# Will this change to a Trainium2 kernel pass its check?

The kernel runs 3 model parts in a row (ast, owsm, falcon3) on the 8 cores of one Trainium2 chip. It is written with Tile and Bass and kept as a source tree under src/, which a build step joins into one file. The check builds it, runs it in the instruction-level simulator with the race detector on, and compares the outputs with a reference. The source before the change passes.

## The change

~~~diff
--- a/src/ast/attend.py
+++ b/src/ast/attend.py
@@ -22,7 +22,9 @@
         out, mixed, root = sent(a)[part(h)[0], :, h // 2, :], mixed.rearrange("p (c t) -> p c t", c=8), root.rearrange("p (c t) -> p c t", c=8)
         done.append(s.dve.step(nc.vector.tensor_tensor(out, mixed, root, ALU.mult)))
         return done[-1]
-    Pipeline(s, tiles, part, finish).run({1: lambda: s.pe.wait(*project.values(s, l, relayed))})
+    values = project.Values(s, l, relayed)
+    values.part(0)
+    Pipeline(s, tiles, lambda t: t % 2 == 1, part, finish).run({1: lambda: values.part(1), 2: lambda: values.part(2), 3: values.ready})
     arrived, free = s.exchange.scatter(f"scatter_a{l}", got(a), sent(a), "R p s b t -> s p b (R t)", [done[-1]])
     s.free.give("send", free)
     return arrived
--- a/src/ast/config.py
+++ b/src/ast/config.py
@@ -1,8 +1,8 @@
 LAYERS, D, KT, FF = 2, 768, 6, 3072
 Q, HALF = 320, 40
 Q_TILES = ((0, 107), (107, 107), (214, 106))
-LOADS = [("a0up4", "a1qkv"), ("a1up5", "in3")]
+LOADS = [("a0down1", "a1up4"), ("in2", "out1")]
 EXCHANGES = ["gather_a0", "scatter_a0", "gather_a1", "scatter_a1", "y0"]
 TURN_BANKS, OUT_BANKS, BACK_BANKS, UP_BANKS, BIAS_BANK, WARM_BANK = (4, 5), (0, 1), (4, 5), (2, 3, 6, 7), 7, 6
-WARM_NORM, WARM_GATHER, WARM_SCATTER, WARM_FEED = 12, (8, 12), 8, 7
+WARM_NORM, WARM_GATHER, WARM_SCATTER, WARM_FEED = 10, (3, 2), 7, 6
 
--- a/src/ast/project.py
+++ b/src/ast/project.py
@@ -55,21 +55,26 @@
         src = a["hall"][:, 4 * i:4 * i + 4].rearrange("p c (k t) -> p k c t", k=KT)
         mark = s.pool.step(nc.gpsimd.tensor_copy(a["hallk"][:].rearrange("p k (c t) -> p k c t", c=C)[:, :, 4 * i:4 * i + 4], src))
     return mark
-def values(s, l, relayed):
-    nc, a, pe, w = s.nc, s.a, s.pe, s.stream.get(f"a{l}qkv")
-    pe.wait(relayed)
-    marks = []
-    for i, (b, n) in enumerate(((6, 2), (7, 2), (6, 1))):
+class Values:
+    def __init__(self, s, l, relayed):
+        self.s, self.l, self.relayed, self.marks = s, l, relayed, []
+    def part(self, i):
+        s, nc, a, pe = self.s, self.s.nc, self.s.a, self.s.pe
+        b, n, w = (6, 7, 6)[i], (2, 2, 1)[i], s.stream.get(f"a{self.l}qkv")
+        pe.wait(self.relayed)
         s.free.take(pe, of=[b])
         for j in range(n):
             t, out = 128 * (2 * i + j), a.bank(b, 384)[:, 192 * j:192 * j + 192]
             nc.tensor.matmul(out, a["ident"][:, 0:1].broadcast_to([128, 128]), a["vrow"][:], start=True, stop=False)
             for k in range(KT):
                 mm = nc.tensor.matmul(out, a["hallk"][:, k, t:t + 128], w[:, k, 384:576], start=False, stop=k == KT - 1)
+        used = pe.step(mm)
         line, copy = ((s.act, nc.scalar.copy), (s.dve, nc.vector.tensor_copy), (s.act, nc.scalar.copy))[i]
-        line.wait(pe.step(mm))
-        marks.append(line.step(copy(a["v"][:, 2 * i:2 * i + n, :].rearrange("p j c -> p (j c)"), a.bank(b, 192 * n))))
-        s.free.give(b, marks[-1])
-    s.stream.done(f"a{l}qkv", pe.last())
-    return marks
+        line.wait(used)
+        self.marks.append(line.step(copy(a["v"][:, 2 * i:2 * i + n, :].rearrange("p j c -> p (j c)"), a.bank(b, 192 * n))))
+        s.free.give(b, self.marks[-1])
+        if i == 2:
+            s.stream.done(f"a{self.l}qkv", used)
+    def ready(self):
+        self.s.pe.wait(*self.marks)
 
--- a/src/common/attention.py
+++ b/src/common/attention.py
@@ -5,7 +5,8 @@
     def __init__(self, q, k, v, nq, group, mix, root, ready, bias=None):
         self.q, self.k, self.v, self.nq, self.group, self.mix, self.root, self.ready, self.bias = q, k, v, nq, group, mix, root, ready, bias
 class Pipeline:
-    def __init__(self, s, tiles, part, finish):
+    def __init__(self, s, tiles, on_dve, part, finish):
+        self.on_dve, self.open = on_dve, []
         self.s, self.nc, self.tiles, self.part, self.finish = s, s.nc, tiles, part, finish
         self.top, self.exp, self.root, self.turned, self.copied, self.mixed = ([None] * len(tiles) for _ in range(6))
     def small(self, t, kind):
@@ -42,7 +43,7 @@
         self.turned[t] = s.pe.step(mm)
         s.dve.wait(self.exp[t])
         self.root[t] = s.dve.step(nc.vector.reciprocal(s.a["roots"][0:n, t:t + 1], self.small(t, 1)))
-        line = s.dve if t % 3 == 2 else s.act
+        line = s.dve if self.on_dve(t) else s.act
         line.wait(self.turned[t], *([self.mixed[t - 2]] if t >= 2 else []))
         copy = nc.scalar.copy if line is s.act else nc.vector.tensor_copy
         self.copied[t] = line.step(copy(s.a["probt"][:, t % 2, :, 0:n], out))
@@ -62,10 +63,8 @@
             mm = nc.tensor.matmul(s.a.bank(b, 512)[:, at:at + x.nq], x.v(j), s.a["probt"][:, t % 2, j, 0:x.nq], start=j == 0, stop=j == 4)
         self.mixed[t] = s.pe.step(mm)
         if t + 1 == len(self.tiles) or self.tiles[t + 1].group != x.group:
-            done = self.close(x, self.mixed[t], rooted if len(banks) == 2 else self.mixed[t])
-            for b in banks:
-                s.free.give(b, done)
-    def close(self, x, mixed, rooted):
+            self.open.append((x, self.mixed[t], rooted if len(banks) == 2 else self.mixed[t], banks))
+    def close(self, x, mixed, rooted, banks):
         s, g = self.s, x.group
         rows, n = self.part(g)
         b, at = x.root
@@ -74,17 +73,20 @@
         s.free.take(s.act, of=[("rootb", g % 2)])
         s.dve.wait(s.act.step(self.nc.scalar.copy(root, s.a.bank(b, 512)[rows, at + x.nq - n:at + x.nq])), mixed)
         done = self.finish(g, s.a.bank(x.mix[0], n)[rows], root)
-        s.free.give(("rootb", g % 2), done)
-        return done
+        for name in (("rootb", g % 2), *banks):
+            s.free.give(name, done)
     def run(self, hooks):
         n = len(self.tiles)
         for t in range(n + 3):
             if t < n:
                 self.scores(t)
+            while self.open:
+                self.close(*self.open.pop())
             if t in hooks:
                 hooks[t]()
             if 0 <= t - 2 < n:
                 self.turn(t - 2)
             if 0 <= t - 3 < n:
                 self.mix(t - 3)
+        self.close(*self.open.pop())
 
--- a/src/owsm/attend.py
+++ b/src/owsm/attend.py
@@ -18,7 +18,8 @@
     def finish(g, mixed, root):
         t = 1 + 128 * (g % 5)
         return s.dve.step(nc.vector.tensor_tensor(a["mixn"][part(g)[0], t:t + 128], mixed, root, ALU.mult))
-    Pipeline(s, tiles, part, finish).run({1: lambda: s.pe.wait(*project.values(s, relayed))} | hooks)
+    values = project.Values(s, relayed)
+    Pipeline(s, tiles, lambda t: t % 3 != 0, part, finish).run({0: lambda: values.part(0), 1: lambda: values.part(1), 3: values.ready} | hooks)
     m = a["mixn"][:]
     windows = bass.AP(tensor=m.tensor, offset=m.offset, ap=[list(m.ap[0]), [T, 8], [1, WIN]])
     recv = a["recv"][:].rearrange("p (r t) -> p r t", r=8)[:, :, 0:WIN]
--- a/src/owsm/config.py
+++ b/src/owsm/config.py
@@ -1,11 +1,11 @@
 D, KT, XT = 1024, 8, 6
 TAPS, MERGE_TAPS = 5, 3
 WIN, EDGE = 82, 3
-LOADS = ("oqkv", "merge1", "up1")
+LOADS = ("mdown2", "fdown3")
 EXCHANGES = ["gather_o", "edges", "scatter_o"]
 TURN_BANKS, UNIT_BANKS, GATE_BANKS, UNIT_TURN_BANKS, BIAS_BANK = (4, 5), (2, 3), (0, 1), (6, 7), 7
 CONV_BANKS, LOC_BANKS, ATT_BANKS, MERGE_BANKS = (0, 1), (2, 3), (4, 5), ((6, 7), (0, 1))
 FLIP_BANKS = (2, 3)
 SUM_BANKS, BACK_BANKS, UP_BANKS, WARM_BANK = (2, 3), (4, 5), (0, 1, 6, 7), 4
-WARM_NORM, WARM_MLP = 12, 7
+WARM_NORM, WARM_MLP = 9, 6
 
--- a/src/owsm/layer.py
+++ b/src/owsm/layer.py
@@ -1,9 +1,8 @@
 from src.owsm import attend, edges, local, merge, mlp, norm, output, project, unit
 from src.owsm.config import LOADS
 def attention(s, after, clean, y0):
-    s.stream.allow(LOADS[0], *after)
     got, hloc = norm.run(s, after)
-    s.stream.allow(LOADS[1], got)
+    s.stream.allow(LOADS[0], got)
     x_ready = norm.residual(s, after)
     folded, biases = project.prepare(s)
     cleared = project.clear(s)
@@ -17,7 +16,7 @@
     s.dve.wait(clean, s.toeplitz)
     extended = []
     arrived = attend.run(s, ready, relayed, {6: lambda: extended.append(edges.extend(s, edges_got))})
-    s.stream.allow(LOADS[2], arrived)
+    s.stream.allow(LOADS[1], arrived)
     y0.arrive()
     return arrived, extended[0], x_ready
 def branches(s, arrived, extended, x_ready, taps):
--- a/src/owsm/plan.py
+++ b/src/owsm/plan.py
@@ -9,7 +9,7 @@
     return [Piece(f"{name}{i}", [128, 4, 1024], [(ALL, src[:, i])]) for i in order]
 def pieces(ins):
     qkv = [((ALL, i), ins["owsm_w_" + n][:, :].rearrange("(k p) n -> p k n", p=128)) for i, n in enumerate("qkv")]
-    return (by_columns(ins, "in", "in", (2, 3, 0, 1)) + [Piece("oqkv", [128, 3, 8, 128], qkv)] + by_columns(ins, "out", "out", range(2))
+    return ([Piece("oqkv", [128, 3, 8, 128], qkv)] + by_columns(ins, "in", "in", (2, 3, 0, 1)) + by_columns(ins, "out", "out", range(2))
             + by_columns(ins, "oo", "o", range(2)) + by_rows(ins, "merge", "merge", (2, 3, 0, 1)) + by_columns(ins, "mup", "mup", range(4))
             + by_rows(ins, "mdown", "mdown", range(4)))
 def rows(ins):
--- a/src/owsm/project.py
+++ b/src/owsm/project.py
@@ -51,20 +51,25 @@
         src = a["hall"][:, 4 * i:4 * i + 4].rearrange("p c (k t) -> p k c t", k=XT)
         mark = s.pool.step(nc.gpsimd.tensor_copy(a["hallk"][:].rearrange("p k (c t) -> p k c t", c=C)[:, :, 4 * i:4 * i + 4], src))
     return mark
-def values(s, relayed):
-    nc, a, pe, w = s.nc, s.a, s.pe, s.stream.get("oqkv")
-    pe.wait(relayed)
-    marks = []
-    for b, j0, n in ((6, 0, 4), (7, 4, 1)):
+class Values:
+    def __init__(self, s, relayed):
+        self.s, self.relayed, self.marks = s, relayed, []
+    def part(self, i):
+        s, nc, a, pe = self.s, self.s.nc, self.s.a, self.s.pe
+        (b, j0, n), w = ((6, 0, 4), (7, 4, 1))[i], s.stream.get("oqkv")
+        pe.wait(self.relayed)
         s.free.take(pe, of=[b])
         for j in range(n):
             t, out = 128 * (j0 + j), a.bank(b, 512)[:, 128 * j:128 * j + 128]
             nc.tensor.matmul(out, a["ident"][:, 0:1].broadcast_to([128, 128]), a["vrow"][:, 0:128], start=True, stop=False)
             for k in range(XT):
                 mm = nc.tensor.matmul(out, a["hallk"][:, k, t:t + 128], w[:, V, k, :], start=False, stop=k == XT - 1)
-        s.act.wait(pe.step(mm))
-        marks.append(s.act.step(nc.scalar.copy(a["v"][:, j0:j0 + n, 0:128], a.bank(b, 128 * n).rearrange("p (j f) -> p j f", j=n))))
-        s.free.give(b, marks[-1])
-    s.stream.done("oqkv", pe.last())
-    return marks
+        used = pe.step(mm)
+        s.act.wait(used)
+        self.marks.append(s.act.step(nc.scalar.copy(a["v"][:, j0:j0 + n, 0:128], a.bank(b, 128 * n).rearrange("p (j f) -> p j f", j=n))))
+        s.free.give(b, self.marks[-1])
+        if i == 1:
+            s.stream.done("oqkv", used)
+    def ready(self):
+        self.s.pe.wait(*self.marks)
 
--- a/src/schedule.py
+++ b/src/schedule.py
@@ -72,7 +72,6 @@
             mark = owsm_layer.branches(s, *marks, made)
         with section(s, "hidden", [y1.done()]):
             got = falcon_norm.send(s, mark)
-            s.stream.allow("fdown3", got)
             y1.send([got])
             res = down.residual(s, y1.rows, y1.got)
             hid = hidden.run(s, falcon_norm.gain(s, got))
~~~

## Review

The diff changes both LOADS tables, drops two s.stream.allow calls and moves the oqkv piece ahead of in2. This look asks where allow, done and get of the stream are defined, and which lines of src/ call them or read LOADS.

~~~text
$ grep -rnE 'stream\.(allow|done|get|extend|start)|LOADS|def (allow|done|get)\b|class Stream|Stream\(' src
src/schedule.py:30:    def done(self):
src/schedule.py:65:        s.stream = Stream(tc, s.sp, s.pe, a.touch, pieces)
src/schedule.py:75:            s.stream.allow("fdown3", got)
src/common/stream.py:8:class Stream:
src/common/stream.py:21:    def allow(self, last, *marks):
src/common/stream.py:34:    def get(self, name, *lines):
src/common/stream.py:38:    def done(self, name, mark):
src/common/setup.py:12:    s.stream.allow("a0qkv")
src/owsm/config.py:4:LOADS = ("oqkv", "merge1", "up1")
src/owsm/output.py:11:        w = s.stream.get(f"oo{i}")
src/owsm/output.py:13:        s.stream.done(f"oo{i}", mark)
src/owsm/layer.py:2:from src.owsm.config import LOADS
src/owsm/layer.py:4:    s.stream.allow(LOADS[0], *after)
src/owsm/layer.py:6:    s.stream.allow(LOADS[1], got)
src/owsm/layer.py:20:    s.stream.allow(LOADS[2], arrived)
src/owsm/mlp.py:35:        w = s.stream.get(f"mup{i}")
src/owsm/mlp.py:37:        s.stream.done(f"mup{i}", mark)
src/owsm/project.py:8:    nc, v, w = s.nc, s.dve, s.stream.get("oqkv", s.pe, s.dve)
src/owsm/project.py:26:    nc, a, pe, w = s.nc, s.a, s.pe, s.stream.get("oqkv")
src/owsm/project.py:55:    nc, a, pe, w = s.nc, s.a, s.pe, s.stream.get("oqkv")
src/owsm/project.py:68:    s.stream.done("oqkv", pe.last())
src/owsm/unit.py:11:        w = s.stream.get(f"in{2 + i}")
src/owsm/unit.py:17:        s.stream.done(f"in{2 + i}", mark)
src/owsm/unit.py:22:        w = s.stream.get(f"in{i}")
src/owsm/unit.py:25:        s.stream.done(f"in{i}", mark)
src/owsm/merge.py:31:        w, rhs = s.stream.get(f"{weights}{k // 4}"), lhs[:, k, :]
src/owsm/merge.py:35:                s.stream.done(f"{weights}{k // 4}", s.pe.step(mm))
src/owsm/merge.py:39:    s.stream.done(f"{weights}{order[-1] // 4}", product.mark)
src/owsm/local.py:21:        w = s.stream.get(f"out{i}")
src/owsm/local.py:25:        s.stream.done(f"out{i}", mark)
src/ast/config.py:4:LOADS = [("a0up4", "a1qkv"), ("a1up5", "in3")]
src/ast/output.py:7:    wa, wb = s.stream.get(f"a{l}oA"), s.stream.get(f"a{l}oB")
src/ast/output.py:14:    s.stream.done(f"a{l}oB", product.mark)
src/ast/layer.py:2:from src.ast.config import LOADS
src/ast/layer.py:5:    s.stream.allow(LOADS[l][0], got)
src/ast/layer.py:10:    s.stream.allow(LOADS[l][1], arrived)
src/ast/feed.py:21:            return s.stream.get(f"a{l}up{m // 4}")[:, k, 128 * (m % 4):128 * (m % 4) + 128]
src/ast/feed.py:23:        s.stream.done(f"a{l}up{(TILES * i + TILES) // 4 - 1}", mark)
src/ast/feed.py:31:        w, rhs = s.stream.get(f"a{l}down{k // 4}"), a["hidt"][:, k, :]
src/ast/feed.py:37:                s.stream.done(f"a{l}down{k // 4}", s.pe.step(mm))
(48 lines in all)
~~~

The grep placed Stream in src/common/stream.py (allow at line 21, get at 34, done at 38). This look asks how pieces are placed, what releases their space, and what each load waits for, since the diff reorders oqkv and moves the gates.

~~~text
$ cat -n src/common/stream.py | sed -n '1,60p'
1	from src.common import arena
2	from src.common.order import Loads
3	LANES = 3
4	class Piece:
5	    def __init__(self, name, shape, parts):
6	        self.name, self.shape, self.parts = name, shape, parts
7	        self.bytes = arena.size(shape, arena.BF)
8	class Stream:
9	    def __init__(self, tc, sp, pe, touch, pieces):
10	        self.nc, self.sp, self.pe, self.touch, self.pieces = tc.nc, sp, pe, touch, pieces
11	        self.lanes = [Loads(tc, f"lane{i}") for i in range(LANES)]
12	        self.index = {p.name: i for i, p in enumerate(pieces)}
13	        self.next, self.limit, self.gates, self.used, self.tile, self.landed = 0, 0, {}, [], {}, {}
14	        at, live = arena.RING, []
15	        for i, p in enumerate(pieces):
16	            if at + p.bytes > arena.END:
17	                at = arena.RING
18	            p.at, at = at, at + p.bytes
19	            p.need = max((j + 1 for j, q in live if q.at < p.at + p.bytes and p.at < q.at + q.bytes), default=0)
20	            live = [(j, q) for j, q in live if j >= p.need] + [(i, p)]
21	    def allow(self, last, *marks):
22	        self.gates[self.limit] = marks
23	        self.limit = self.index[last] + 1
24	        self.run()
25	    def run(self):
26	        while self.next < self.limit and self.pieces[self.next].need <= len(self.used):
27	            p, lane = self.pieces[self.next], self.lanes[self.next % LANES]
28	            self.sp.wait(lane.all(), *self.gates.pop(self.next, ()), *self.used[p.need - 1:p.need] if p.need else ())
29	            t = self.tile[p.name] = self.touch(self.nc.alloc_sbuf_tensor_at("w_" + p.name, p.shape, arena.BF, offset=p.at))
30	            for where, src in p.parts:
31	                lane.start(self.nc.sync.dma_start(out=t[where], in_=src))
32	            self.landed[p.name] = lane.all()
33	            self.next += 1
34	    def get(self, name, *lines):
35	        for line in lines or (self.pe,):
36	            line.wait(self.landed[name])
37	        return self.touch(self.tile[name])
38	    def done(self, name, mark):
39	        self.used += [mark] * (self.index[name] + 1 - len(self.used))
40	        self.run()
~~~

Stream fills used up to the finished piece's index with one mark, so finishing a later piece frees earlier ones; load gates sit on SP before the loads. The hunk of src/owsm/layer.py drops an allow there. This look asks whether the in pieces are consumed before or after oqkv in the owsm layer.

~~~text
$ cat -n src/owsm/layer.py | sed -n '1,50p'
1	from src.owsm import attend, edges, local, merge, mlp, norm, output, project, unit
2	from src.owsm.config import LOADS
3	def attention(s, after, clean, y0):
4	    s.stream.allow(LOADS[0], *after)
5	    got, hloc = norm.run(s, after)
6	    s.stream.allow(LOADS[1], got)
7	    x_ready = norm.residual(s, after)
8	    folded, biases = project.prepare(s)
9	    cleared = project.clear(s)
10	    unit_marks, gate = unit.project(s, hloc)
11	    centred = unit.centre(s, unit_marks)
12	    ready = project.keys_and_queries(s, got, folded, biases, cleared)
13	    relayed = project.relay(s, got)
14	    own = unit.turn(s, centred)
15	    edges_got = edges.gather(s, [*own, gate], clean)
16	    y0.send(after)
17	    s.dve.wait(clean, s.toeplitz)
18	    extended = []
19	    arrived = attend.run(s, ready, relayed, {6: lambda: extended.append(edges.extend(s, edges_got))})
20	    s.stream.allow(LOADS[2], arrived)
21	    y0.arrive()
22	    return arrived, extended[0], x_ready
23	def branches(s, arrived, extended, x_ready, taps):
24	    loc = local.run(s, extended, taps)
25	    att = output.run(s, arrived)
26	    return mlp.run(s, merge.run(s, att, loc, x_ready))
~~~

Stream.done at src/common/stream.py:38-40 releases all pieces with a lower index. The grep placed in2+i and in{i} at src/owsm/unit.py:11-25. This look asks at which points of the unit the four in pieces are fetched and finished, and with which PE marks.

~~~text
$ cat -n src/owsm/unit.py | sed -n '1,50p'
1	from concourse import mybir
2	from src.common import hidden, norm
3	from src.common.arena import T
4	from src.owsm.config import EDGE, GATE_BANKS, KT, UNIT_BANKS, UNIT_TURN_BANKS
5	ALU, ACT = mybir.AluOpType, mybir.ActivationFunctionType
6	def project(s, hloc):
7	    nc, a = s.nc, s.a
8	    s.pe.wait(*hloc)
9	    unit, gate = [], []
10	    for i, b in enumerate(UNIT_BANKS):
11	        w = s.stream.get(f"in{2 + i}")
12	        s.free.take(s.pe, of=[b])
13	        nc.tensor.matmul(a.bank(b, 512)[0:T], s.rows.pick("b_in", T, 1024), s.rows.row("b_in", 1024 + 512 * i, 512), start=True, stop=False)
14	        for k in range(KT):
15	            mm = nc.tensor.matmul(a.bank(b, 512)[0:T], a["hloc"][:, k, :], w[:, k, :], start=False, stop=k == KT - 1)
16	        mark = s.pe.step(mm)
17	        s.stream.done(f"in{2 + i}", mark)
18	        s.act.wait(mark)
19	        unit.append(s.act.step(nc.scalar.activation(a["u32"][0:T, 512 * i:512 * i + 512], a.bank(b, 512)[0:T], ACT.Gelu_apprx_tanh)))
20	        s.free.give(b, unit[-1])
21	    for i, b in enumerate(GATE_BANKS):
22	        w = s.stream.get(f"in{i}")
23	        hidden.open_bank(s, b, "b_in", 512 * i, 4, lambda lo: s.rows.pick("b_in", T, lo))
24	        mark = s.pe.step(hidden.add_tiles(s, b, 4, lambda k, m: w[:, k, 128 * m:128 * m + 128], [a["hloc"][:, k, :] for k in range(KT)]))
25	        s.stream.done(f"in{i}", mark)
26	        s.act.wait(mark)
27	        gate.append(s.act.step(nc.scalar.activation(a["aext"][:, 4 * i:4 * i + 4, 1:T + 1], a.bank(b, 320).rearrange("p (m t) -> p m t", m=4), ACT.Gelu_apprx_tanh)))
28	        s.free.give(b, gate[-1])
29	    s.table("natural_log_exp")
30	    return unit, gate[-1]
31	def centre(s, unit):
32	    u = s.a["u32"][0:T]
33	    root = norm.moments(s, [u[:, 0:512], u[:, 512:1024]], unit)
34	    return norm.centre(s, u, 1024, root)
35	def turn(s, marks):
36	    nc, a, done = s.nc, s.a, [None, None]
37	    for i, (ps, mark) in enumerate(norm.turn(s, UNIT_TURN_BANKS, KT, marks)):
38	        line = (s.dve, s.act)[i]
39	        line.wait(mark)
40	        for k in range(4):
41	            out, g, b = a["uext"][:, 4 * i + k, EDGE:EDGE + T], s.cols[1].col("g_s", 4 * i + k), s.cols[1].col("b_s", 4 * i + k)
42	            if i == 0:
43	                done[i] = s.dve.step(nc.vector.tensor_scalar(out, ps[:, k, :], g, b, ALU.mult, ALU.add))
44	            else:
45	                done[i] = s.act.step(nc.scalar.activation(out, ps[:, k, :], ACT.Identity, bias=b, scale=g))
46	        s.free.give(UNIT_TURN_BANKS[i], done[i])
47	    return done
~~~

The diff splits values in src/owsm/project.py, whose lines 8, 26 and 55 fetch oqkv by the grep. This look asks which other reads of oqkv exist before values, and whether their engine is PE, DVE or another, because the release mark of the piece must cover each of them.

~~~text
$ cat -n src/owsm/project.py | sed -n '1,70p'
1	from concourse import mybir
2	from src.common import fold
3	from src.common.arena import C, T
4	from src.owsm.config import BIAS_BANK, KT, XT
5	ALU, ACT = mybir.AluOpType, mybir.ActivationFunctionType
6	Q, K, V = range(3)
7	def prepare(s):
8	    nc, v, w = s.nc, s.dve, s.stream.get("oqkv", s.pe, s.dve)
9	    norm_bias = [s.cols[1].col16("b_a", k) for k in range(KT)]
10	    _, biases = fold.bias_columns(s, BIAS_BANK, 0, [(f"b_{n}", 0, [w[:, i, k, :] for k in range(KT)], norm_bias) for i, n in enumerate("qk")], [])
11	    used, row = fold.value_row(s, BIAS_BANK, "b_v", [w[:, V, k, :] for k in range(KT)], norm_bias)
12	    s.pe.wait(row)
13	    by_tile = w[:].rearrange("p n k f -> p k n f")
14	    v.wait(fold.gains(s, by_tile, by_tile, [s.cols[1].col("g_a", k) for k in range(KT)], [used]))
15	    return v.step(nc.vector.tensor_tensor(by_tile[:, 0:KT - XT], by_tile[:, 0:KT - XT], by_tile[:, XT:KT], ALU.add)), biases
16	def clear(s):
17	    g = s.pool
18	    s.free.take(g, of=["send"])
19	    g.step(s.nc.gpsimd.memset(s.a["mixn"][:], 0.0))
20	    for h in range(2):
21	        g.wait(g.last())
22	        g.step(s.nc.gpsimd.memset(s.a["qt"][64 - 64 * h:128 - 64 * h, h, :], 0.0))
23	    g.wait(g.last())
24	    return g.last()
25	def keys_and_queries(s, got, folded, biases, cleared):
26	    nc, a, pe, w = s.nc, s.a, s.pe, s.stream.get("oqkv")
27	    hall = a["hall"][:].rearrange("p c (k t) -> p c k t", k=XT)
28	    pe.wait(folded, got)
29	    done = {}
30	    for n, banks in ((K, (0, 1)), (Q, (2, 3))):
31	        for i, b in enumerate(banks):
32	            s.free.take(pe, of=[b])
33	            for k in range(XT):
34	                mm = nc.tensor.matmul(a.bank(b, 320), w[:, n, k, :], hall[:, 4 * i:4 * i + 4, k, :], start=k == 0, stop=k == XT - 1)
35	        done[n] = pe.step(mm)
36	    s.act.wait(done[K], biases)
37	    out = a["kt"][:, 0, :].rearrange("p (i c) -> p i c", i=2)
38	    keys = s.act.step(nc.scalar.activation(out, a.bank(0, 320, 2), ACT.Identity, bias=a["biases"][:, K:K + 1]))
39	    s.dve.wait(done[Q], biases, cleared)
40	    for h in range(2):
41	        r = slice(64 * h, 64 * h + 64)
42	        out = a["qt"][r, h, :].rearrange("p (i c) -> p i c", i=2)
43	        queries = s.dve.step(nc.vector.tensor_scalar(out, a.bank(2, 320, 2)[r], a["biases"][r, Q:Q + 1], 0.125, ALU.add, ALU.mult))
44	    for b in range(4):
45	        s.free.give(b, keys if b < 2 else queries)
46	    return keys, queries
47	def relay(s, got):
48	    nc, a = s.nc, s.a
49	    s.pool.wait(got)
50	    for i in range(2):
51	        src = a["hall"][:, 4 * i:4 * i + 4].rearrange("p c (k t) -> p k c t", k=XT)
52	        mark = s.pool.step(nc.gpsimd.tensor_copy(a["hallk"][:].rearrange("p k (c t) -> p k c t", c=C)[:, :, 4 * i:4 * i + 4], src))
53	    return mark
54	def values(s, relayed):
55	    nc, a, pe, w = s.nc, s.a, s.pe, s.stream.get("oqkv")
56	    pe.wait(relayed)
57	    marks = []
58	    for b, j0, n in ((6, 0, 4), (7, 4, 1)):
59	        s.free.take(pe, of=[b])
60	        for j in range(n):
61	            t, out = 128 * (j0 + j), a.bank(b, 512)[:, 128 * j:128 * j + 128]
62	            nc.tensor.matmul(out, a["ident"][:, 0:1].broadcast_to([128, 128]), a["vrow"][:, 0:128], start=True, stop=False)
63	            for k in range(XT):
64	                mm = nc.tensor.matmul(out, a["hallk"][:, k, t:t + 128], w[:, V, k, :], start=False, stop=k == XT - 1)
65	        s.act.wait(pe.step(mm))
66	        marks.append(s.act.step(nc.scalar.copy(a["v"][:, j0:j0 + n, 0:128], a.bank(b, 128 * n).rearrange("p (j f) -> p j f", j=n))))
67	        s.free.give(b, marks[-1])
68	    s.stream.done("oqkv", pe.last())
69	    return marks
~~~

The read lines show unit.project (layer.py:10) finishing in2 to in1 before keys_and_queries (line 12) and values read oqkv; with oqkv now earlier, line 39 of the stream would mark it used by in2's mark. This look asks for RING, END and the assembly of all pieces.

~~~text
$ grep -rnE 'Piece\(|RING|END\b|\.pieces|pieces\(|by_columns|by_rows|^def size|BF\b.*=|END =' src
src/schedule.py:64:        pieces = ast_plan.pieces(ins) + owsm_plan.pieces(ins) + falcon_plan.pieces(ins)
src/common/arena.py:2:BF, F32 = mybir.dt.bfloat16, mybir.dt.float32
src/common/arena.py:3:BASE, END = 16512, 229344
src/common/arena.py:5:def size(shape, dtype):
src/common/arena.py:22:ATTEND, ATTEND_END = plan([
src/common/arena.py:25:OWSM, OWSM_END = plan([
src/common/arena.py:29:], ATTEND_END)
src/common/arena.py:34:    plan([("fall", [P, C, 8 * T], BF), ("fh", [P, 16, 96], BF), ("fsilu", [P, 2, 384], F32), ("fhid", [P, 8, 96], BF)], ATTEND["hallk"][0]),
src/common/arena.py:37:RING = OWSM_END
src/common/arena.py:38:PLAN = FIXED | ATTEND | OWSM
src/common/arena.py:41:assert FIXED["hidt"][0] + size([P, 1280], F32) <= AT and OVER[-2][1] <= ATTEND_END and OVER[-1][1] <= OWSM_END
src/common/arena.py:45:        self.slab = self.nc.alloc_sbuf_tensor("arena", [P, (END - self.nc.sbuf_base) // 2 - 64], BF)
src/common/stream.py:10:        self.nc, self.sp, self.pe, self.touch, self.pieces = tc.nc, sp, pe, touch, pieces
src/common/stream.py:14:        at, live = arena.RING, []
src/common/stream.py:16:            if at + p.bytes > arena.END:
src/common/stream.py:17:                at = arena.RING
src/common/stream.py:26:        while self.next < self.limit and self.pieces[self.next].need <= len(self.used):
src/common/stream.py:27:            p, lane = self.pieces[self.next], self.lanes[self.next % LANES]
src/common/stream.py:29:            t = self.tile[p.name] = self.touch(self.nc.alloc_sbuf_tensor_at("w_" + p.name, p.shape, arena.BF, offset=p.at))
src/owsm/plan.py:4:def by_columns(ins, name, key, order):
src/owsm/plan.py:6:    return [Piece(f"{name}{i}", [128, 8, 512], [(ALL, src[:, :, 512 * i:512 * i + 512])]) for i in order]
src/owsm/plan.py:7:def by_rows(ins, name, key, order):
src/owsm/plan.py:9:    return [Piece(f"{name}{i}", [128, 4, 1024], [(ALL, src[:, i])]) for i in order]
src/owsm/plan.py:10:def pieces(ins):
src/owsm/plan.py:12:    return (by_columns(ins, "in", "in", (2, 3, 0, 1)) + [Piece("oqkv", [128, 3, 8, 128], qkv)] + by_columns(ins, "out", "out", range(2))
src/owsm/plan.py:13:            + by_columns(ins, "oo", "o", range(2)) + by_rows(ins, "merge", "merge", (2, 3, 0, 1)) + by_columns(ins, "mup", "mup", range(4))
src/owsm/plan.py:14:            + by_rows(ins, "mdown", "mdown", range(4)))
src/ast/plan.py:4:def pieces(ins):
src/ast/plan.py:8:        out.append(Piece(f"a{l}qkv", [128, KT, 576], parts))
src/ast/plan.py:10:        out.append(Piece(f"a{l}oA", [128, 4, D], [(ALL, wo[0:128])]))
src/ast/plan.py:11:        out.append(Piece(f"a{l}oB", [128, 4, D], [(slice(64, 128), wo[128:192])]))
src/ast/plan.py:13:        out += [Piece(f"a{l}up{i}", [128, KT, 512], [(ALL, up[:, :, 512 * i:512 * i + 512])]) for i in range(6)]
src/ast/plan.py:15:        out += [Piece(f"a{l}down{i}", [128, 4, D], [(ALL, down[:, i])]) for i in range(6)]
src/falcon3/plan.py:3:def pieces(ins):
src/falcon3/plan.py:8:            out.append(Piece(f"{n}{i}", [128, 16, 256], [(ALL, src[:, :, 256 * i:256 * i + 256])]))
src/falcon3/plan.py:10:    return out + [Piece(f"fdown{i}", [128, 2, 2048], [(ALL, src[:, i])]) for i in range(4)]
~~~

The grep gave the piece shapes of the ast and owsm plans, END = 229344, and RING as OWSM_END from src/common/arena.py, without its value. This look asks which arena entries and sizes give OWSM_END, so that the ring addresses of oqkv and of later pieces can be worked out.

~~~text
$ cat -n src/common/arena.py | sed -n '1,60p'
1	from concourse import mybir
2	BF, F32 = mybir.dt.bfloat16, mybir.dt.float32
3	BASE, END = 16512, 229344
4	P, T, C = 128, 80, 8
5	def size(shape, dtype):
6	    n = 1
7	    for d in shape[1:]:
8	        n *= d
9	    return -(-n * (2 if dtype == BF else 4) // 32) * 32
10	def plan(entries, at):
11	    out = {}
12	    for name, shape, dtype in entries:
13	        out[name] = (at, shape, dtype)
14	        at += size(shape, dtype)
15	    return out, at
16	FIXED, AT = plan([
17	    ("ident", [P, P], BF), ("flip", [P, P], BF), ("cols", [P, 384], F32), ("cols16", [P, 32], BF), ("rows", [P, 1024], BF), ("qrows", [P, 640], BF),
18	    ("stats", [P, 64], F32), ("small", [P, 64], F32), ("roots", [P, 16], BF), ("rootb", [P, 2, 320], BF), ("biases", [P, 16], F32), ("x", [P, 1024], F32), ("y_bf", [P, 1024], BF),
19	    ("xhat", [P, 1024], BF), ("xmine", [P, 8 * T], BF), ("hmine", [P, 8, T], BF), ("yt", [P, 8, T], BF), ("hall", [P, C, 6 * T], BF), ("send", [P, 672], BF),
20	    ("recv", [P, C * 84], BF), ("vrow", [P, 192], BF), ("hidt", [P, 24, T], BF), ("spare", [P, 640], BF),
21	], BASE)
22	ATTEND, ATTEND_END = plan([
23	    ("hallk", [P, 6, C * T], BF), ("qt", [P, 2, 640], BF), ("kt", [P, 2, 640], BF), ("v", [P, 5, 192], BF), ("prob", [P, 3, 640], BF), ("probt", [P, 2, 5, P], BF),
24	], AT)
25	OWSM, OWSM_END = plan([
26	    ("hloc", [P, 8, T], BF), ("aext", [P, 8, 82], BF), ("uext", [P, 8, 86], BF), ("edge", [P, 2, 40], BF), ("edges", [P, 10, 2, 40], BF),
27	    ("valid", [P, 96], BF), ("pick", [P, 2, 96], BF), ("gated", [P, 8, 82], BF), ("pair", [P, 16, 82], BF), ("merged", [P, 16, T], BF),
28	    ("taps", [P, 40, P], BF), ("mtaps", [P, 48, P], BF),
29	], ATTEND_END)
30	OVER = [
31	    plan([("raw", [P, 2, P], F32)], FIXED["hidt"][0]), plan([("u32", [P, 1024], F32)], FIXED["hidt"][0]), plan([("biased", [P, 2, 640], F32)], FIXED["hidt"][0]),
32	    plan([("mixn", [P, 672], BF)], FIXED["send"][0]), plan([("toeplitz", [P, 2, 1152], BF)], OWSM["pair"][0]), plan([("hankel", [P, 2, 1152], BF)], OWSM["mtaps"][0] + 7680),
33	    plan([("stage", [P, 3, P], BF)], OWSM["gated"][0]),
34	    plan([("fall", [P, C, 8 * T], BF), ("fh", [P, 16, 96], BF), ("fsilu", [P, 2, 384], F32), ("fhid", [P, 8, 96], BF)], ATTEND["hallk"][0]),
35	    plan([("fpart", [P, 2048], BF), ("fgot", [P, C, 256], BF), ("fres", [P, 256], BF), ("ffin", [P, 256], BF), ("fout", [P, C, 256], BF)], OWSM["taps"][0]),
36	]
37	RING = OWSM_END
38	PLAN = FIXED | ATTEND | OWSM
39	for over, _ in OVER:
40	    PLAN = PLAN | over
41	assert FIXED["hidt"][0] + size([P, 1280], F32) <= AT and OVER[-2][1] <= ATTEND_END and OVER[-1][1] <= OWSM_END
42	class Arena:
43	    def __init__(self, tc):
44	        self.nc = tc.nc
45	        self.slab = self.nc.alloc_sbuf_tensor("arena", [P, (END - self.nc.sbuf_base) // 2 - 64], BF)
46	        self.psum = self.nc.alloc_psum_tensor("banks", [P, 8, 512], F32)
47	        self.t = {name: self.nc.alloc_sbuf_tensor_at(name, shape, dtype, offset=at) for name, (at, shape, dtype) in PLAN.items()}
48	        self.touched = {}
49	    def __getitem__(self, name):
50	        return self.touch(self.t[name])
51	    def touch(self, tensor):
52	        return self.touched.setdefault(tensor.name, tensor)
53	    def bank(self, b, width, n=1):
54	        return self.psum[:, b:b + n, 0:width] if n > 1 else self.psum[:, b, 0:width]
55	    def bank_bf(self, b, width):
56	        return self.psum[:, b, 0:width // 2].bitcast(BF)
~~~

arena.py gives RING = OWSM_END = 72864 + 35328 = 108192. From there oqkv lies at ring offsets 67584 to 73728 and mup1 at 65536 to 73728, need 31, within the mdown2 limit. This look asks how lib/concourse places and polices overlapping tensors.

~~~text
$ grep -rnE 'def alloc_sbuf_tensor_at|[Rr]ace|stale|overlap.*(tensor|alloc)|uninit|unwritten|owner' lib/concourse
(library or docs, not printed)
~~~

Overwriting oqkv through mup1 is one hazard; others are the postponed close, bank gives and values hooks in Pipeline. This look asks, in src/common/attention.py from the diff, which banks and tiles scores, turn, mix and close take and give, and in which order.

~~~text
$ cat -n src/common/attention.py | sed -n '1,80p'
1	from concourse import mybir
2	ALU, ACT, AX = mybir.AluOpType, mybir.ActivationFunctionType, mybir.AxisListType
3	SCORES, TURN, MIX = ((0, 1), (2, 3)), (4, 5), (6, 7)
4	class Tile:
5	    def __init__(self, q, k, v, nq, group, mix, root, ready, bias=None):
6	        self.q, self.k, self.v, self.nq, self.group, self.mix, self.root, self.ready, self.bias = q, k, v, nq, group, mix, root, ready, bias
7	class Pipeline:
8	    def __init__(self, s, tiles, part, finish):
9	        self.s, self.nc, self.tiles, self.part, self.finish = s, s.nc, tiles, part, finish
10	        self.top, self.exp, self.root, self.turned, self.copied, self.mixed = ([None] * len(tiles) for _ in range(6))
11	    def small(self, t, kind):
12	        n = self.tiles[t].nq
13	        return self.s.a["small"][0:n, 3 * t + kind:3 * t + kind + 1]
14	    def prob(self, t):
15	        return self.s.a["prob"][0:self.tiles[t].nq, t % 3]
16	    def scores(self, t):
17	        s, nc, x = self.s, self.nc, self.tiles[t]
18	        s.pe.wait(*x.ready)
19	        s.free.take(s.pe, of=SCORES[t % 2])
20	        out = s.a.bank(SCORES[t % 2][0], 320, 2)[0:x.nq]
21	        for i in range(2):
22	            mm = nc.tensor.matmul(out[:, i, :], x.q, x.k[:, 320 * i:320 * i + 320], start=True, stop=True)
23	        s.dve.wait(s.pe.step(mm), *([self.exp[t - 2]] if x.bias is not None and t >= 2 else []))
24	        if x.bias is None:
25	            src, sign = out, 1.0
26	            self.top[t] = s.dve.step(nc.vector.tensor_reduce(self.small(t, 0), out, AX.XY, ALU.max, negate=True))
27	        else:
28	            src, sign = s.a["biased"][0:x.nq, t % 2, :].rearrange("q (i r) -> q i r", i=2), -1.0
29	            bias = x.bias.rearrange("q (i r) -> q i r", i=2)
30	            self.top[t] = s.dve.step(nc.vector.tensor_tensor_reduce(src, out, bias, -1.0, 3.0e38, ALU.add, ALU.min, self.small(t, 0)))
31	        s.act.wait(self.top[t], *([self.turned[t - 3]] if t >= 3 else []))
32	        self.exp[t] = s.act.step(nc.scalar.activation(self.prob(t).rearrange("q (i r) -> q i r", i=2), src, ACT.Exp, bias=self.small(t, 0), scale=sign, accum_out=self.small(t, 1)))
33	        for b in SCORES[t % 2]:
34	            s.free.give(b, self.exp[t] if x.bias is None else self.top[t])
35	    def turn(self, t):
36	        s, nc, n, b = self.s, self.nc, self.tiles[t].nq, TURN[t % 2]
37	        s.pe.wait(self.exp[t])
38	        s.free.take(s.pe, of=[b])
39	        out = s.a.bank_bf(b, 640).rearrange("p (j q) -> p j q", j=5)[:, :, 0:n]
40	        for j in range(5):
41	            mm = nc.tensor.transpose(out[:, j, :], self.prob(t)[:, 128 * j:128 * j + 128], s.a["ident"][0:n, 0:n])
42	        self.turned[t] = s.pe.step(mm)
43	        s.dve.wait(self.exp[t])
44	        self.root[t] = s.dve.step(nc.vector.reciprocal(s.a["roots"][0:n, t:t + 1], self.small(t, 1)))
45	        line = s.dve if t % 3 == 2 else s.act
46	        line.wait(self.turned[t], *([self.mixed[t - 2]] if t >= 2 else []))
47	        copy = nc.scalar.copy if line is s.act else nc.vector.tensor_copy
48	        self.copied[t] = line.step(copy(s.a["probt"][:, t % 2, :, 0:n], out))
49	        s.free.give(b, self.copied[t])
50	    def mix(self, t):
51	        s, nc, x = self.s, self.nc, self.tiles[t]
52	        banks = sorted({x.mix[0], x.root[0]})
53	        if t == 0 or self.tiles[t - 1].group != x.group:
54	            s.free.take(s.pe, of=banks)
55	        s.pe.wait(self.root[t])
56	        b, at = x.root
57	        mm = nc.tensor.matmul(s.a.bank(b, 512)[:, at:at + x.nq], s.a["roots"][0:x.nq, t:t + 1].broadcast_to([x.nq, 128]), s.a["ident"][0:x.nq, 0:x.nq], start=True, stop=True)
58	        rooted = s.pe.step(mm)
59	        s.pe.wait(self.copied[t])
60	        b, at = x.mix
61	        for j in range(5):
62	            mm = nc.tensor.matmul(s.a.bank(b, 512)[:, at:at + x.nq], x.v(j), s.a["probt"][:, t % 2, j, 0:x.nq], start=j == 0, stop=j == 4)
63	        self.mixed[t] = s.pe.step(mm)
64	        if t + 1 == len(self.tiles) or self.tiles[t + 1].group != x.group:
65	            done = self.close(x, self.mixed[t], rooted if len(banks) == 2 else self.mixed[t])
66	            for b in banks:
67	                s.free.give(b, done)
68	    def close(self, x, mixed, rooted):
69	        s, g = self.s, x.group
70	        rows, n = self.part(g)
71	        b, at = x.root
72	        root = s.a["rootb"][rows, g % 2, 0:n]
73	        s.act.wait(rooted)
74	        s.free.take(s.act, of=[("rootb", g % 2)])
75	        s.dve.wait(s.act.step(self.nc.scalar.copy(root, s.a.bank(b, 512)[rows, at + x.nq - n:at + x.nq])), mixed)
76	        done = self.finish(g, s.a.bank(x.mix[0], n)[rows], root)
77	        s.free.give(("rootb", g % 2), done)
78	        return done
79	    def run(self, hooks):
80	        n = len(self.tiles)
~~~

Stream.run at src/common/stream.py:27-32 starts each load through a Loads lane imported from src/common/order.py. This look asks what lane.start and lane.all count, how free.take and free.give order banks, and whether any of them would make the mup1 load wait for more than the in2 mark.

~~~text
$ cat -n src/common/order.py | sed -n '1,80p'
1	class Line:
2	    def __init__(self, tc, eng, name):
3	        self.eng, self.sem, self.n, self.seen = eng, tc.alloc_semaphore(name), 0, {}
4	    def step(self, inst):
5	        inst.then_inc(self.sem, 1)
6	        self.n += 1
7	        return self, self.n
8	    def last(self):
9	        return self, self.n
10	    def wait(self, *marks):
11	        for by, n in marks:
12	            if n > self.seen.get(by, 0):
13	                self.eng.wait_ge(by.sem, n)
14	                self.seen[by] = n
15	class Loads:
16	    def __init__(self, tc, name):
17	        self.sem, self.n = tc.alloc_semaphore(name), 0
18	    def start(self, dma):
19	        dma.then_inc(self.sem, 16)
20	        self.n += 16
21	    def all(self):
22	        return self, self.n
23	class Arrival:
24	    def __init__(self, handle):
25	        self.handle, self.sem, self.n = handle, handle.sem, 0
26	    def add(self, n):
27	        self.n += n
28	        return self, self.n
29	class Credits:
30	    def __init__(self):
31	        self.users = {}
32	    def take(self, *lines, of):
33	        for name in of:
34	            marks = self.users.pop(name, ())
35	            for line in lines:
36	                line.wait(*marks)
37	    def give(self, name, *marks):
38	        self.users[name] = [*self.users.get(name, ()), *marks]
~~~

order.py shows a lane as one counting semaphore and gives no wait beyond that lane and the mark in used; the lib grep was swamped by the word trace and did not answer. This look asks what docs say the race detector reports when an unordered DMA write overlaps an engine read.

~~~text
$ grep -rnE 'race detector|race condition|[^t]race:|\braces?\b.*(DMA|SBUF|memory|order)' docs
(library or docs, not printed)
~~~

PE order after in2 runs through in3, in0 and in1 to keys_and_queries, with DVE and fold.gains also writing oqkv. The grep of Piece gave src/ast/plan.py lines 8 to 15, the sizes ahead of oqkv. This look asks for the whole order there, to settle the ring offsets.

~~~text
$ cat -n src/ast/plan.py | sed -n '1,30p'
1	from src.ast.config import D, FF, KT, LAYERS
2	from src.common.stream import Piece
3	ALL = slice(None)
4	def pieces(ins):
5	    out = []
6	    for l in range(LAYERS):
7	        parts = [((ALL, ALL, slice(192 * i, 192 * i + 192)), ins["ast_w_" + n][l].rearrange("(k p) n -> p k n", p=128)) for i, n in enumerate("qkv")]
8	        out.append(Piece(f"a{l}qkv", [128, KT, 576], parts))
9	        wo = ins["ast_w_o"][l].rearrange("(g r) n -> r g n", g=4)
10	        out.append(Piece(f"a{l}oA", [128, 4, D], [(ALL, wo[0:128])]))
11	        out.append(Piece(f"a{l}oB", [128, 4, D], [(slice(64, 128), wo[128:192])]))
12	        up = ins["ast_w_up"][l].rearrange("(k p) n -> p k n", p=128)
13	        out += [Piece(f"a{l}up{i}", [128, KT, 512], [(ALL, up[:, :, 512 * i:512 * i + 512])]) for i in range(6)]
14	        down = ins["ast_w_down"][l].rearrange("(i k p) n -> p i k n", p=128, k=4)
15	        out += [Piece(f"a{l}down{i}", [128, 4, D], [(ALL, down[:, i])]) for i in range(6)]
16	    return out
17	def names(n):
18	    return [f"a{l}b_{n}" for l in range(LAYERS)]
19	def rows(ins):
20	    up = ins["ast_b_up"][:, :].rearrange("l (r f) -> (l r) f", f=1024)
21	    return [(0, names("up"), FF // 1024, up, 0), (6, names("o"), 1, ins["ast_b_o"][:, :], 0), (8, names("down"), 1, ins["ast_b_down"][:, :], 0)]
22	def projection_rows(ins):
23	    return [(0, names(n), 1, ins["ast_b_" + n][:, :], 192 * i) for i, n in enumerate("qkv")]
24	def columns(ins):
25	    return [([f"a{l}{n}" for l in range(LAYERS)], ins["ast_" + n][:, :].rearrange("l (k f) -> (l k) f", f=128)) for n in ("g_a", "b_a", "g_m", "b_m")]
26	BIAS16 = ("a0b_a", LAYERS * KT)
~~~

src/ast/plan.py lines 4 to 16 confirm 92928 bytes per ast layer and so the ring offsets; the docs lines did not show the exact report for an unordered DMA write. The bank order of Pipeline was followed in attention.py up to line 80. Open: fold.gains, the Pipeline tile lists, and the fdown3 gate. Does the check report the mup1 load against the reads of oqkv?

## Verdict

1. The change moves oqkv ahead of in2, in3, in0 and in1 in the stream, allows loads up to mdown2 straight after the norm, and splits values.
2. Stream.done (stream.py:38-40) fills used up to the finished index with one mark. After project.prepare (layer.py:8), which already reads oqkv, consumption is unit.project (line 10), then keys_and_queries (line 12), then values. Before, oqkv followed the in pieces, so their done calls could not release it; values' own done did.
3. Now done("in2") at unit.py:17 also marks oqkv as used, with the PE mark of in2's matmuls. The later done("oqkv") adds nothing.
4. Ring offsets from 108192: each ast layer takes 6912 + 14 * 6144 = 92928 bytes. a1up1 wraps to 0, a1down5 ends at 67584, and oqkv takes 67584 to 73728. out1 wraps to 0; after oo0, oo1, four merge pieces and mup0, mup1 takes 65536 to 73728. It covers oqkv, index 30, so its need is 31.
5. After done("in2") used holds 32 marks and mdown2 is allowed, so Stream.run issues mup1. Line 28 waits for its lane, gates and in2's mark. The PE reads of oqkv at project.py:34 and in values come later, and no wait orders them before that DMA write.
6. Pipeline: the postponed close gives banks before the next mix takes them, and each Line or Credits wait names an earlier mark; no cycle was seen. Open: fold.gains, the tile lists, the fdown3 gate. The oqkv overwrite weighs most: a data race.

Forecast: data race.

## The check

~~~text
tile_stack_ast_owsm_falcon3.py: 44 modules, 1458 lines
E   concourse.bass_interp.WorkerRaceCondition: Worker process crashed during simulation: 1 (exit code 1), 2 (exit code 1), 3 (exit code 1), 4 (exit code 1), 5 (exit code 1), 6 (exit code 1), 7 (exit code 1), 8 (exit code 1)
E   Worker 1 raised bass_rust.RaceCondition: Single-core race (core 0)
E   WRITE(timed_kernel/w_mup1_2431) without proper synchronization with prior op READ(timed_kernel/w_oqkv_1316) which is PE instruction #1439, but this WRITE is only synchronized with PE instructions through #1339. The current op is SDMA packets on HWDGE queue of SP (qSPDynamicHW) engines 0,1,2,3,4,5,6,7,8,9,10,11,12,13,14,15 (#66 on engine 0).
E   Prior Instruction I-2576 :  PE Matmult out=[dt.float32@banks_set+1536:[[4096, 128], [1, 320]]] in=[dt.bfloat16@timed_kernel/hall_111_set+1920:[[3840, 128], [480, 4], [1, 80]], dt.bfloat16@timed_kernel/w_oqkv_1316_set:[[3072, 128], [1, 128]]] start_tensor_calc=True stop_tensor_calc=False tile_size=(128, 128) tile_position=(0, 0)  layer=timed_kernel
E   Current Instruction I-2432 :  SP DMACopy wait:S[pe]>=178 out=[dt.bfloat16@timed_kernel/w_mup1_2431_set:[[4096, 128], [512, 8], [1, 512]]] in=[dt.bfloat16@owsm_w_mup_set+512:[[2048, 128], [262144, 8], [1, 512]]] queue=qSPDynamicHW mode=Copy oob_is_err=True cce_op=AluOpType.bypass single_packet=False ant_dge_precooked=True  update:S[lane2]+=16 layer=timed_kernel
E   Prior READ AP: PhysicalAccessPattern(ap=[[3072, 128], [1, 128]], offset=0, dtype=dt.bfloat16, dynamic_ap_info=None, memref='timed_kernel/w_oqkv_1316', memsetref='timed_kernel/w_oqkv_1316_set', shape_register=None, bass_ap=None)
E   Current WRITE AP: PhysicalAccessPattern(ap=[[4096, 128], [512, 8], [1, 512]], offset=0, dtype=dt.bfloat16, dynamic_ap_info=None, memref='timed_kernel/w_mup1_2431', memsetref='timed_kernel/w_mup1_2431_set', shape_register=None, bass_ap=None)
E   Shadow view of prior READ:893
E   Shadow view of current WRITE:1613
E   Prior Instruction Traceback:
E     File "test_sim_stack_ast_owsm_falcon3.py", line 1161, in test_tile_stack_ast_owsm_falcon3
E       _rtest()
E     File "test_sim_stack_ast_owsm_falcon3.py", line 867, in test_tile_stack_ast_owsm_falcon3
E       _ret = tile_stack_ast_owsm_falcon3_kernel(tc, ins, outs)
E     File "src/main.py:9, in tile_stack_ast_owsm_falcon3_kernel
E       schedule__run(tc, ins, outs)
E     File "src/schedule.py:69, in schedule__run
E       marks = owsm_layer__attention(s, mark, clean, y0)
E     File "src/owsm/layer.py:11, in owsm_layer__attention
E       ready = owsm_project__keys_and_queries(s, got, folded, biases, cleared)
E     File "src/owsm/project.py:34, in owsm_project__keys_and_queries
E       mm = nc.tensor.matmul(a.bank(b, 320), w[:, n, k, :], hall[:, 4 * i:4 * i + 4, k, :], start=k == 0, stop=k == owsm_config__XT - 1)
E   Current Instruction Traceback:
E     File "test_sim_stack_ast_owsm_falcon3.py", line 1161, in test_tile_stack_ast_owsm_falcon3
E       _rtest()
E     File "test_sim_stack_ast_owsm_falcon3.py", line 867, in test_tile_stack_ast_owsm_falcon3
E       _ret = tile_stack_ast_owsm_falcon3_kernel(tc, ins, outs)
E     File "src/main.py:9, in tile_stack_ast_owsm_falcon3_kernel
E       schedule__run(tc, ins, outs)
E     File "src/schedule.py:69, in schedule__run
E       marks = owsm_layer__attention(s, mark, clean, y0)
E     File "src/owsm/layer.py:9, in owsm_layer__attention
E       unit_marks, gate = owsm_unit__project(s, hloc)
E     File "src/owsm/unit.py:17, in owsm_unit__project
E       s.stream.done(f"in{2 + i}", mark)
E     File "src/common/stream.py:40, in done
E       self.run()
E     File "src/common/stream.py:31, in run
E       lane.start(self.nc.sync.dma_start(out=t[where], in_=src))
E   caused by RuntimeError: in instruction I-2432: OpDebugInfo(OpDebugInfoData { op_name: None, tensorizer_id: None, filename: Some("tile_stack_ast_owsm_falcon3.py"), lineno: Some(180), bass_funcname: Some("common_stream__Stream.run"), kernel_name: Some("test_tile_stack_ast_owsm_falcon3:timed_kernel"), 
E   (The other workers' errors are in this exception's `raised`, and on stderr.)
1 failed
~~~

## Finding the cause

The run reported w_mup1, issued from unit.py:17 behind in2's mark, racing with the PE read of w_oqkv at project.py:34. LOADS now reaches fdown3 behind arrived, so later releases matter too. This look asks in which order merge finishes its pieces, against the plan order (2, 3, 0, 1).

~~~text
$ cat -n src/owsm/merge.py | sed -n '1,60p'
1	from src.common.arena import T
2	from src.common.tokens import Product
3	from src.owsm.config import BACK_BANKS, KT, MERGE_BANKS, MERGE_TAPS, SUM_BANKS
4	ORDER = (1, 0)
5	def run(s, att, loc, x_ready):
6	    nc, a = s.nc, s.a
7	    ready = {0: att, 1: loc}
8	    copied = {}
9	    for h in ORDER:
10	        s.pe.wait(*ready[h])
11	        for b, k0, n in ((MERGE_BANKS[h][0], 0, 6), (MERGE_BANKS[h][1], 6, 2)):
12	            s.free.take(s.pe, of=[b])
13	            for k in range(k0, k0 + n):
14	                f = 8 * h + k
15	                out = a.bank(b, T * n)[:, T * (k - k0):T * (k - k0) + T]
16	                nc.tensor.matmul(out, a["ident"][:], a["pair"][:, f, 1:T + 1], start=True, stop=False)
17	                for j in range(MERGE_TAPS):
18	                    mm = nc.tensor.matmul(out, a["mtaps"][:, MERGE_TAPS * f + j, :], a["pair"][:, f, j:j + T], start=False, stop=j == MERGE_TAPS - 1)
19	            mark = s.pe.step(mm)
20	            line, copy = (s.dve, nc.vector.tensor_copy) if n == 6 else (s.act, nc.scalar.copy)
21	            line.wait(mark)
22	            done = line.step(copy(a["merged"][:, 8 * h + k0:8 * h + k0 + n, :].rearrange("p k t -> p (k t)"), a.bank(b, T * n)))
23	            s.free.give(b, done)
24	            copied |= {8 * h + k: done for k in range(k0, k0 + n)}
25	    s.dve.wait(x_ready)
26	    return tail(s, "merge", a["merged"], copied, [8 * h + k for h in ORDER for k in range(8)])
27	def tail(s, weights, lhs, ready, order, last=False):
28	    product, terms = Product(s, SUM_BANKS, BACK_BANKS, KT, "b_" + weights), []
29	    for i, k in enumerate(order):
30	        s.pe.wait(ready[k])
31	        w, rhs = s.stream.get(f"{weights}{k // 4}"), lhs[:, k, :]
32	        if i < 12:
33	            mm = product.add(lambda m: w[:, k % 4, 128 * m:128 * m + 128], rhs)
34	            if k % 4 == 3:
35	                s.stream.done(f"{weights}{k // 4}", s.pe.step(mm))
36	        else:
37	            terms.append((lambda m, w=w, k=k: w[:, k % 4, 128 * m:128 * m + 128], rhs))
38	    marks = product.finish(terms, last)
39	    s.stream.done(f"{weights}{order[-1] // 4}", product.mark)
40	    return marks
~~~

The same gate at layer.py now allows every falcon piece through fdown3 once arrived holds. This look asks how src/owsm/mlp.py fetches mup and finishes mdown, because each done there fills used and may start falcon loads earlier than before.

~~~text
$ cat -n src/owsm/mlp.py | sed -n '1,60p'
1	from concourse import mybir
2	from src.common import hidden, norm, warm
3	from src.common.arena import T
4	from src.owsm import merge
5	from src.owsm.config import D, KT, TURN_BANKS, UP_BANKS, WARM_BANK, WARM_MLP
6	ALU, ACT = mybir.AluOpType, mybir.ActivationFunctionType
7	def normed(s, after):
8	    nc, a, x = s.nc, s.a, s.a["x"][0:T]
9	    root = norm.moments(s, [x[:, 0:512], x[:, 512:1024]], after)
10	    halves = norm.turn(s, TURN_BANKS, KT, norm.centre(s, x, D, root))
11	    s.free.take(s.dve, s.act, of=["hmine"])
12	    marks = []
13	    for i, (ps, mark) in enumerate(halves):
14	        line = (s.dve, s.act)[i]
15	        line.wait(mark)
16	        for k in range(4):
17	            out, g, b = a["hmine"][:, 4 * i + k, :], s.cols[1].col("g_m", 4 * i + k), s.cols[1].col("b_m", 4 * i + k)
18	            if i == 0:
19	                done = s.dve.step(nc.vector.tensor_scalar(out, ps[:, k, :], g, b, ALU.mult, ALU.add))
20	            else:
21	                done = s.act.step(nc.scalar.activation(out, ps[:, k, :], ACT.Identity, bias=b, scale=g))
22	            marks.append(done)
23	        s.free.give(TURN_BANKS[i], done)
24	    s.table("silu")
25	    return marks
26	def run(s, after):
27	    nc, a = s.nc, s.a
28	    for i, b in enumerate(UP_BANKS):
29	        hidden.open_bank(s, b, "b_mup", 512 * i, 4, lambda lo: s.rows.pick("b_mup", T, lo))
30	    warm.keep(s, WARM_BANK, WARM_MLP)
31	    ready = normed(s, after)
32	    s.free.take(s.act, of=["hidt"])
33	    silu = {}
34	    for i, b in enumerate(UP_BANKS):
35	        w = s.stream.get(f"mup{i}")
36	        mark = s.pe.step(hidden.add_tiles(s, b, 4, lambda k, m: w[:, k, 128 * m:128 * m + 128], [a["hmine"][:, k, :] for k in range(KT)], ready))
37	        s.stream.done(f"mup{i}", mark)
38	        s.act.wait(mark)
39	        done = s.act.step(nc.scalar.activation(a["hidt"][:, 4 * i:4 * i + 4, :].rearrange("p m t -> p (m t)"), a.bank(b, 320), ACT.Silu))
40	        s.free.give(b, done)
41	        silu |= {4 * i + m: done for m in range(4)}
42	    s.table("natural_log_exp")
43	    return merge.tail(s, "mdown", a["hidt"], silu, range(16), last=True)
~~~

The fault lies in the fill of used by a done call on an in piece. Before the done calls of the unit are moved, this look asks which lines of src/falcon3 finish or fetch stream pieces, since the earlier grep did not list these files because of its cut.

~~~text
$ grep -rnE '\.done\(f?"|stream\b' src/falcon3
src/falcon3/down.py:10:        w = s.stream.get(f"fdown{k // 2}")
src/falcon3/mlp.py:25:                w, c = s.stream[f"{n}{2 * i + m // 2}"], 128 * (m % 2)
src/falcon3/mlp.py:32:        pairs = [(a["fhid"][:, k, :], s.stream[f"fdown{k // 2}"][:, k % 2, 512 * c:512 * c + 512]) for k in range(8)]
src/falcon3/plan.py:1:from src.common.stream import Piece
src/falcon3/hidden.py:12:                    w = s.stream.get(f"{name}{2 * i + m // 2}")[:, k, 128 * (m % 2):128 * (m % 2) + 128]
src/falcon3/hidden.py:15:        s.stream.done(f"up{2 * i + 1}", mark)
~~~

Values.part in the changed owsm project.py should hold the last PE read of oqkv and its done call. This look asks for the exact lines there now, so that the release of the oqkv and in pieces can hang on that mark.

~~~text
$ cat -n src/owsm/project.py | sed -n '54,76p'
54	class Values:
55	    def __init__(self, s, relayed):
56	        self.s, self.relayed, self.marks = s, relayed, []
57	    def part(self, i):
58	        s, nc, a, pe = self.s, self.s.nc, self.s.a, self.s.pe
59	        (b, j0, n), w = ((6, 0, 4), (7, 4, 1))[i], s.stream.get("oqkv")
60	        pe.wait(self.relayed)
61	        s.free.take(pe, of=[b])
62	        for j in range(n):
63	            t, out = 128 * (j0 + j), a.bank(b, 512)[:, 128 * j:128 * j + 128]
64	            nc.tensor.matmul(out, a["ident"][:, 0:1].broadcast_to([128, 128]), a["vrow"][:, 0:128], start=True, stop=False)
65	            for k in range(XT):
66	                mm = nc.tensor.matmul(out, a["hallk"][:, k, t:t + 128], w[:, V, k, :], start=False, stop=k == XT - 1)
67	        used = pe.step(mm)
68	        s.act.wait(used)
69	        self.marks.append(s.act.step(nc.scalar.copy(a["v"][:, j0:j0 + n, 0:128], a.bank(b, 128 * n).rearrange("p (j f) -> p j f", j=n))))
70	        s.free.give(b, self.marks[-1])
71	        if i == 1:
72	            s.stream.done("oqkv", used)
73	    def ready(self):
74	        self.s.pe.wait(*self.marks)
~~~

merge and mlp finish their pieces in plan order, and falcon hidden finishes up pieces in rising order. With arrived now a gate on mdown3, SP may wait for it in a later section. This look asks how src/schedule.py bounds the sections, and the exchange handles, around attention and branches.

~~~text
$ cat -n src/schedule.py | sed -n '1,80p'
1	from src.ast import config as ast_config
2	from src.ast import layer as ast_layer
3	from src.ast import plan as ast_plan
4	from src.common import setup
5	from src.common.arena import BF, T
6	from src.common.exchange import CORES, Exchange
7	from src.common.section import section
8	from src.common.state import State
9	from src.common.stream import Stream
10	from src.falcon3 import config as falcon_config
11	from src.falcon3 import down, hidden
12	from src.falcon3 import norm as falcon_norm
13	from src.falcon3 import plan as falcon_plan
14	from src.owsm import config as owsm_config
15	from src.owsm import edges
16	from src.owsm import layer as owsm_layer
17	from src.owsm import plan as owsm_plan
18	from src.owsm import positions
19	from src.owsm import taps
20	class Result:
21	    def __init__(self, s, name, width):
22	        self.s, self.name, self.width = s, name, width
23	        self.rows, self.home = s.nc.dram_tensor(name, [640, width], BF), s.tc.alloc_semaphore(name + "_home")
24	    def send(self, after):
25	        self.got, gone = self.s.exchange.gather(self.name, self.rows[:, :], self.s.a["y_bf"][0:T, 0:self.width], "R t d -> S (R t) d", after)
26	        self.s.free.give("y_bf", gone)
27	    def arrive(self):
28	        self.s.pool.wait(self.got)
29	        self.s.nc.gpsimd.drain().then_inc(self.home, 1)
30	    def done(self):
31	        return self.home, 1, [self.rows[:, :]]
32	    def store(self, out):
33	        for i in range(2):
34	            c = slice(self.width // 2 * i, self.width // 2 * (i + 1))
35	            self.s.nc.sync.dma_start(out=out[:, c], in_=self.rows[:, c])
36	def ast(s):
37	    marks, x = setup.begin(s), s.a["y_bf"][0:T, 0:768]
38	    clean, made, hankel = [], [], []
39	    def columns():
40	        for i, c in enumerate(s.cols[1:]):
41	            c.turn(s.ident, ast_config.TURN_BANKS[i])
42	        clean.append(edges.clear(s))
43	    def diagonals(l):
44	        if l == 0:
45	            hankel.append(positions.load(s))
46	        made.append(taps.build(s, l, ast_config.LAYERS))
47	    def bias():
48	        s.toeplitz = positions.flip(s, hankel[0])
49	    def nothing():
50	        pass
51	    for l in range(ast_config.LAYERS):
52	        others = [bias if l else lambda: setup.rest(s), nothing if l else columns, lambda: diagonals(l)]
53	        marks = ast_layer.run(s, l, x, marks, others)
54	        x = s.a["x"][0:T, 0:768]
55	    return marks, made[-1], clean[0]
56	def run(tc, ins, outs):
57	    s = State(tc, ins, outs)
58	    nc, a = s.nc, s.a
59	    y0, y1 = Result(s, "y0", 768), Result(s, "y1", 1024)
60	    names = ast_config.EXCHANGES + owsm_config.EXCHANGES + falcon_config.EXCHANGES
61	    shared = [a[n][:] for n in ("hall", "recv", "edges", "fall", "fgot", "fout")] + [y0.rows[:, :], y1.rows[:, :]]
62	    with nc.allow_low_precision("bf16 matmul operands"), tc.collective(replica_groups=CORES, shared_outs=shared, sems=2 * len(names)) as handle:
63	        s.exchange = Exchange(s, handle, names)
64	        pieces = ast_plan.pieces(ins) + owsm_plan.pieces(ins) + falcon_plan.pieces(ins)
65	        s.stream = Stream(tc, s.sp, s.pe, a.touch, pieces)
66	        with section(s, "ast"):
67	            mark, made, clean = ast(s)
68	        with section(s, "owsm", [y0.done()]):
69	            marks = owsm_layer.attention(s, mark, clean, y0)
70	        y0.store(outs[0])
71	        with section(s, "branches"):
72	            mark = owsm_layer.branches(s, *marks, made)
73	        with section(s, "hidden", [y1.done()]):
74	            got = falcon_norm.send(s, mark)
75	            y1.send([got])
76	            res = down.residual(s, y1.rows, y1.got)
77	            hid = hidden.run(s, falcon_norm.gain(s, got))
78	            y1.arrive()
79	        y1.store(outs[1])
80	        with section(s, "down"):
~~~

The gates passed to allow are marks of exchanges, whose waits come out on SP. This look asks where Arrival objects are made and where the SP line is waited on in src/.

~~~text
$ grep -rnE 'Arrival\(|wait_inc|s\.sp\b|self\.sp\b|\.clear\(|nc\.sync' src
src/schedule.py:35:            self.s.nc.sync.dma_start(out=out[:, c], in_=self.rows[:, c])
src/schedule.py:42:        clean.append(edges.clear(s))
src/schedule.py:65:        s.stream = Stream(tc, s.sp, s.pe, a.touch, pieces)
src/schedule.py:81:            s.sp.wait(down.finish(s, down.run(s, hid), res))
src/schedule.py:83:        nc.sync.dma_start(out=outs[2][:, :], in_=a["fout"][0:96].rearrange("t r c -> t (r c)"))
src/common/stream.py:10:        self.nc, self.sp, self.pe, self.touch, self.pieces = tc.nc, sp, pe, touch, pieces
src/common/stream.py:28:            self.sp.wait(lane.all(), *self.gates.pop(self.next, ()), *self.used[p.need - 1:p.need] if p.need else ())
src/common/stream.py:31:                lane.start(self.nc.sync.dma_start(out=t[where], in_=src))
src/common/setup.py:11:    x.start(nc.sync.dma_start(out=a["y_bf"][0:T, 0:768], in_=ins["ast_x"][:, :]))
src/common/setup.py:19:    s.qrows = Rows(s, "qrows", s.sp, ast_plan.projection_rows(ins) + owsm_plan.projection_rows(ins), consts.fill(s, s.dve, "qrows"))
src/common/setup.py:20:    s.rows = Rows(s, "rows", s.sp, ast_plan.rows(ins) + owsm_plan.rows(ins), consts.fill(s, s.pool, "rows"))
src/common/setup.py:29:    for line in (s.pe, s.pool, s.sp):
src/common/state.py:8:        engines = {"pe": nc.tensor, "act": nc.scalar, "dve": nc.vector, "pool": nc.gpsimd, "sp": nc.sync}
src/common/state.py:9:        self.pe, self.act, self.dve, self.pool, self.sp = (Line(tc, e, n) for n, e in engines.items())
src/common/exchange.py:6:        self.got = {n: Arrival(handle.sems[2 * i]) for i, n in enumerate(names)}
src/common/exchange.py:7:        self.sent = {n: Arrival(handle.sems[2 * i + 1]) for i, n in enumerate(names)}
src/owsm/layer.py:8:    cleared = project.clear(s)
src/falcon3/down.py:27:    s.sp.wait(got)
src/falcon3/down.py:28:    loads.start(s.nc.sync.dma_start(out=s.a["fres"][0:N], in_=y1[FIRST:FIRST + N, bass.ds((s.core(s.sp) % 4) * 256, 256)]))
src/falcon3/mlp.py:39:    nc.sync.dma_start(out=s.outs[2][:, :], in_=a["fout"][0:N].rearrange("t r c -> t (r c)"))
~~~

Every gate in layer.py names an exchange mark already emitted. The cause is settled as the early release of oqkv. Does the kernel pass once all five pieces are released behind the last PE read of oqkv?

The message names the SP write of w_mup1, emitted by done at src/owsm/unit.py:17 and waiting for pe >= 178, against the PE read of w_oqkv at src/owsm/project.py:34. Stream.done (stream.py:39) fills used up to the finished index. The change in src/owsm/plan.py put oqkv before in2, so done("in2") also released oqkv with in2's mark. mup1 lies at ring offsets 65536 to 73728, over oqkv at 67584 to 73728, and its need of 31 was met. The allow up to mdown2 let it start. keys_and_queries and values read oqkv after that mark, with nothing holding the write back. done("oqkv") in Values.part came too late to add a mark.

~~~diff
--- a/src/owsm/project.py
+++ b/src/owsm/project.py
@@ -69,7 +69,7 @@
         self.marks.append(s.act.step(nc.scalar.copy(a["v"][:, j0:j0 + n, 0:128], a.bank(b, 128 * n).rearrange("p (j f) -> p j f", j=n))))
         s.free.give(b, self.marks[-1])
         if i == 1:
-            s.stream.done("oqkv", used)
+            s.stream.done("in1", used)
     def ready(self):
         self.s.pe.wait(*self.marks)
 
--- a/src/owsm/unit.py
+++ b/src/owsm/unit.py
@@ -14,7 +14,6 @@
         for k in range(KT):
             mm = nc.tensor.matmul(a.bank(b, 512)[0:T], a["hloc"][:, k, :], w[:, k, :], start=False, stop=k == KT - 1)
         mark = s.pe.step(mm)
-        s.stream.done(f"in{2 + i}", mark)
         s.act.wait(mark)
         unit.append(s.act.step(nc.scalar.activation(a["u32"][0:T, 512 * i:512 * i + 512], a.bank(b, 512)[0:T], ACT.Gelu_apprx_tanh)))
         s.free.give(b, unit[-1])
@@ -22,7 +21,6 @@
         w = s.stream.get(f"in{i}")
         hidden.open_bank(s, b, "b_in", 512 * i, 4, lambda lo: s.rows.pick("b_in", T, lo))
         mark = s.pe.step(hidden.add_tiles(s, b, 4, lambda k, m: w[:, k, 128 * m:128 * m + 128], [a["hloc"][:, k, :] for k in range(KT)]))
-        s.stream.done(f"in{i}", mark)
         s.act.wait(mark)
         gate.append(s.act.step(nc.scalar.activation(a["aext"][:, 4 * i:4 * i + 4, 1:T + 1], a.bank(b, 320).rearrange("p (m t) -> p m t", m=4), ACT.Gelu_apprx_tanh)))
         s.free.give(b, gate[-1])
~~~

The kernel likely passes. oqkv, in2, in3, in0 and in1 are now released together by the PE mark of the last values matmul, which follows all their PE reads. mup1 is the first load that needs one of them, so the loads before it stay early, and the new order of oqkv is kept.

~~~text
tile_stack_ast_owsm_falcon3.py: 44 modules, 1456 lines
Relative error of output 0 in the simulator: 4.431e-03
Relative error of output 1 in the simulator: 5.514e-03
Relative error of output 2 in the simulator: 6.321e-03
1 passed
~~~

The fix was run again with one part left out at a time (lines of the changed kernel):
- src/owsm/project.py:72: not needed, the check passes without it.
- src/owsm/unit.py:17: needed; without it: E   concourse.bass_interp.WorkerRaceCondition: Worker process crashed during simulation: 1 (exit code 1), 2 (exit code 1), 3 (exit code 1), 4 (exit code 1), 5 (exit code 1), 6 (exit code 1), 7 (exit c
- src/owsm/unit.py:25: needed; without it: E   concourse.bass_interp.WorkerRaceCondition: Worker process crashed during simulation: 1 (exit code 1), 2 (exit code 1), 3 (exit code 1), 4 (exit code 1), 5 (exit code 1), 6 (exit code 1), 7 (exit c

What is left of the fix, which passes:

~~~diff
--- a/src/owsm/unit.py
+++ b/src/owsm/unit.py
@@ -14,7 +14,6 @@
         for k in range(KT):
             mm = nc.tensor.matmul(a.bank(b, 512)[0:T], a["hloc"][:, k, :], w[:, k, :], start=False, stop=k == KT - 1)
         mark = s.pe.step(mm)
-        s.stream.done(f"in{2 + i}", mark)
         s.act.wait(mark)
         unit.append(s.act.step(nc.scalar.activation(a["u32"][0:T, 512 * i:512 * i + 512], a.bank(b, 512)[0:T], ACT.Gelu_apprx_tanh)))
         s.free.give(b, unit[-1])
@@ -22,7 +21,6 @@
         w = s.stream.get(f"in{i}")
         hidden.open_bank(s, b, "b_in", 512 * i, 4, lambda lo: s.rows.pick("b_in", T, lo))
         mark = s.pe.step(hidden.add_tiles(s, b, 4, lambda k, m: w[:, k, 128 * m:128 * m + 128], [a["hloc"][:, k, :] for k in range(KT)]))
-        s.stream.done(f"in{i}", mark)
         s.act.wait(mark)
         gate.append(s.act.step(nc.scalar.activation(a["aext"][:, 4 * i:4 * i + 4, 1:T + 1], a.bank(b, 320).rearrange("p (m t) -> p m t", m=4), ACT.Gelu_apprx_tanh)))
         s.free.give(b, gate[-1])
~~~

## Why

Stream.done in src/common/stream.py fills used, in plan order, up to the finished piece with one mark. The change in src/owsm/plan.py placed oqkv before in2, so done("in2") at src/owsm/unit.py:17 also released oqkv, which keys_and_queries and Values.part still had to read. Stream.run then issued mup1, whose ring bytes overlap oqkv, on the SP queue behind pe >= 178. The failing run raised RaceCondition: the write of w_mup1 against the PE read of w_oqkv at src/owsm/project.py:34. Without the done calls at unit.py:17 and 25 the check passed; when either removal was left out of the fix, it raised WorkerRaceCondition.

In these runs the kernel raced when a done on an in piece planned after oqkv came before the last read of oqkv, and passed when no done released oqkv before that read.

Read before the verdict: src/common/stream.py:1-60, src/owsm/layer.py:1-50, src/owsm/unit.py:1-50, src/owsm/project.py:1-70, src/common/arena.py:1-60, src/common/attention.py:1-80, src/common/order.py:1-80, src/ast/plan.py:1-30.
